# Will this change to a Trainium2 kernel pass its check?

The kernel runs 3 model parts in a row (unet, mamba780, pythia1b) on the 8 cores of one Trainium2 chip. It is written with Tile and Bass and kept as a source tree under src/, which a build step joins into one file. The check builds it, runs it in the instruction-level simulator with the race detector on, and compares the outputs with a reference. The source before the change passes.

## The change

~~~diff
--- a/src/common/kit.py
+++ b/src/common/kit.py
@@ -9,6 +9,6 @@
         self.sections = Sections(tc)
         self.stream = Stream(tc)
         nc = tc.nc
-        self.pid, self.apid, self.ppid = nc.sync.partition_id(), nc.scalar.partition_id(), nc.gpsimd.partition_id()
+        self.pid, self.apid, self.vpid = nc.sync.partition_id(), nc.scalar.partition_id(), nc.vector.partition_id()
         self.arena.pack("const", 0, *consts.PLACES)
 
--- a/src/common/warm.py
+++ b/src/common/warm.py
@@ -1,8 +1,10 @@
 def warm(k, name, count, bank=7):
+    with k.sections.open(name) as s:
+        busy(k, s, count, bank)
+def busy(k, s, count, bank=7):
     a, T = k.arena, k.nc.tensor
-    with k.sections.open(name) as s:
-        for _ in range(count):
-            ins = T.matmul(a.bank[bank][:, :], lhsT=a["ident"][:, :], rhs=a["blank"][:, :], start=True, stop=True)
-        s.pe.up(ins)
-        s.pe.owns(a["ident"], a["blank"], a.bank[bank])
+    for _ in range(count):
+        ins = T.matmul(a.bank[bank][:, :], lhsT=a["ident"][:, :], rhs=a["blank"][:, :], start=True, stop=True)
+    s.pe.up(ins)
+    s.pe.owns(a["ident"], a["blank"], a.bank[bank])
 
--- a/src/mamba/layer.py
+++ b/src/mamba/layer.py
@@ -14,17 +14,17 @@
     words = mybir.dt.int32
     gather(k.tc, (a["ma.pays"][:, :, :].bitcast(words), a["ma.pay"][:, :].bitcast(words), "R p n -> S p R n", None))
     prep.wrap(k)
-    rows.partial(k, 0, 4)
-    tail.finish(k)
+    tail.finish(k, lambda s: rows.partial(k, s, 0, 5))
+def rest(k, s, part):
+    rows.partial(k, s, *((5, 8), (8, 12))[part])
 def reduce(k):
     a = k.arena
-    rows.partial(k, 4, 9)
-    reduce_columns(k.tc, *((a[f"ma.sum{i}"][:, :], a[f"ma.part{i}"][:, :], "R p (S c) -> S p c") for i in range(3)), stream=ROWS)
+    part, total = a["ma.part"][:, :, :, :].rearrange("p s i c -> p (s i c)"), a["ma.sum"][:, :, :].rearrange("p i c -> p (i c)")
+    reduce_columns(k.tc, (total, part, "R p (S x) -> S p x"), stream=ROWS)
 def rows_out(k):
     a = k.arena
-    rows.finish(k, k.ppid)
-    gather(k.tc, *((a[f"ma.y1.{i}"][:, :], a[f"ma.y1s{i}"][:, :], "R p c -> S p (R c)", None) for i in range(3)), stream=ROWS)
+    rows.finish(k, k.vpid)
+    gather(k.tc, (a["ma.y1"][:, :, :], a["ma.y1s"][:, :, :], "R p i c -> S p i (R c)", None), stream=ROWS)
 def store(k, outs):
-    for i in range(3):
-        k.nc.sync.dma_start(out=outs[1][128 * i : 128 * i + 128, :], in_=k.arena[f"ma.y1.{i}"][:, :])
+    k.nc.sync.dma_start(out=outs[1][:, :].rearrange("(i p) c -> p i c", p=128), in_=k.arena["ma.y1"][:, :, :])
 
--- a/src/mamba/plan.py
+++ b/src/mamba/plan.py
@@ -22,6 +22,6 @@
         ("ma.res", [128, 12, 24], BF16), ("ma.mid", [128, 12, 24], F32), ("ma.tot", [128, 27], F32), ("ma.pay", [128, 342], BF16), ("ma.pays", [128, 8, 342], BF16), ("xp", [128, 16, 24], BF16),
     )
     a.pack("u", 32768, ("ma.acc", [128, VAL + 2, POS], F32))
-    a.pack("u", 32768, *((f"ma.part{i}", [128, 1536], BF16) for i in range(3)), *((f"ma.{n}{i}", [128, 192], BF16) for n in ("sum", "y1s") for i in range(3)))
-    a.pack("u", 32768 + 7680 + 5120 + 3904, *((f"ma.y1.{i}", [128, 1536], BF16) for i in range(3)))
+    a.pack("u", 32768, ("ma.part", [128, 8, 3, 192], BF16), ("ma.sum", [128, 3, 192], BF16), ("ma.y1s", [128, 3, 192], BF16))
+    a.pack("u", 32768 + 7680 + 5120 + 3904, ("ma.y1", [128, 3, 1536], BF16))
 
--- a/src/mamba/rows.py
+++ b/src/mamba/rows.py
@@ -2,37 +2,33 @@
 from concourse import mybir
 from src.mamba.config import GROUP, VAL
 ALU = mybir.AluOpType
-BANKS = (0, 1, 2, 5)
+BANKS = (1, 2, 5, 6)
 RING = len(BANKS)
-def partial(k, first, last):
+def partial(k, s, first, last):
     nc, a = k.nc, k.arena
-    T, V, A, yg, wo = nc.tensor, nc.vector, nc.scalar, a["ma.yg"], a["ma.wo"]
-    with k.sections.open(f"ma.rows{first}") as s:
-        freed = []
-        for at in range(last - first):
-            i, n = divmod(first + at, 3)
-            bank, part = a.bank[BANKS[at % RING]], a[f"ma.part{i}"]
-            if at >= RING:
-                line, count = freed[at - RING]
-                line.hold(T, count)
-            for m in range(VAL):
-                ins = T.matmul(bank[:, :], lhsT=yg[:, m, 128 * i : 128 * i + 128], rhs=wo[:, m, 512 * n : 512 * n + 512], start=m == 0, stop=m == VAL - 1)
-            e, line = (V, s.dve) if at % 2 else (A, s.act)
-            s.pe.hold(e, s.pe.up(ins))
-            freed.append((line, line.up((V.tensor_copy if at % 2 else A.copy)(out=part[:, 512 * n : 512 * n + 512], in_=bank[:, :]))))
-            line.owns(part, bank)
-            s.pe.owns(bank)
-        s.pe.owns(yg, wo)
+    T, A, yg, wo, part = nc.tensor, nc.scalar, a["ma.yg"], a["ma.wo"], a["ma.part"]
+    freed = []
+    for at in range(last - first):
+        i, n = divmod(first + at, 4)
+        bank = a.bank[BANKS[at % RING]]
+        if at >= RING:
+            s.act.hold(T, freed[at - RING])
+        for m in range(VAL):
+            ins = T.matmul(bank[:, 0:384], lhsT=yg[:, m, 128 * i : 128 * i + 128], rhs=wo[:, m, 384 * n : 384 * n + 384], start=m == 0, stop=m == VAL - 1)
+        s.pe.hold(A, s.pe.up(ins))
+        freed.append(s.act.up(A.copy(out=part[:, 2 * n : 2 * n + 2, i, :], in_=bank[:, 0:384].rearrange("p (s c) -> p s c", c=GROUP))))
+        s.act.owns(bank)
+        s.pe.owns(bank)
+    s.pe.owns(yg, wo)
+    s.act.owns(part)
 def finish(k, pid):
     nc, a = k.nc, k.arena
-    P, tot = nc.gpsimd, a["ma.tot"]
+    V, tot, total, y1s = nc.vector, a["ma.tot"], a["ma.sum"], a["ma.y1s"]
     with k.sections.open("ma.y1") as s:
         for i in range(3):
-            total, y1s, y0 = a[f"ma.sum{i}"], a[f"ma.y1s{i}"], a[f"y0.{i}"]
-            s.pool.up(P.tensor_scalar(out=total[:, :], in0=total[:, :], scalar1=tot[:, 24 + i : 25 + i], scalar2=None, op0=ALU.mult))
-            s.pool.chain(P)
-            s.pool.up(P.tensor_tensor(out=y1s[:, :], in0=total[:, :], in1=y0[:, bass.ds(pid * GROUP, GROUP)], op=ALU.add))
-            s.pool.done(y1s)
-            s.pool.owns(total, y0)
-        s.pool.owns(tot)
+            y0 = a[f"y0.{i}"]
+            s.dve.up(V.scalar_tensor_tensor(
+                out=y1s[:, i, :], in0=total[:, i, :], scalar=tot[:, 24 + i : 25 + i], in1=y0[:, bass.ds(pid * GROUP, GROUP)], op0=ALU.mult, op1=ALU.add))
+            s.dve.owns(y0)
+        s.dve.owns(tot, total, y1s)
 
--- a/src/mamba/tail.py
+++ b/src/mamba/tail.py
@@ -28,11 +28,12 @@
         s.pe.owns(y2, yg, wo, ones)
         s.dve.owns(pay)
         s.all_own(bank)
-def finish(k):
+def finish(k, fill):
     nc, a = k.nc, k.arena
     T, V, pays, tot, xp, res = nc.tensor, nc.vector, a["ma.pays"], a["ma.tot"], a["xp"], a["ma.res"]
     bank = a.bank[SUM]
     with k.sections.open("ma.finish") as s:
+        fill(s)
         preload(k, LOGS)
         for r in range(8):
             ins = T.matmul(bank[:, 0:N], lhsT=a["ident"][:, :], rhs=pays[:, r, 0:N], start=r == 0, stop=r == 7)
--- a/src/pythia/layer.py
+++ b/src/pythia/layer.py
@@ -1,7 +1,7 @@
 from src.common.exchange import gather
 from src.pythia import attend, finish, mlp, norm, qkv
-def enter(k):
-    norm.run(k)
+def enter(k, fill):
+    norm.run(k, fill)
 def project(k):
     qkv.run(k)
 def attention(k):
--- a/src/pythia/norm.py
+++ b/src/pythia/norm.py
@@ -5,7 +5,7 @@
 from src.pythia.plan import at
 ALU = mybir.AluOpType
 SUMS = 0
-def run(k):
+def run(k, fill):
     nc, a = k.nc, k.arena
     T, A, V, P, xp, ones, col = nc.tensor, nc.scalar, nc.vector, nc.gpsimd, a["xp"], a["ones"], a["py.col"]
     x2, mean, var, c, cm, ha, hm, xb = (a["py." + n] for n in ("x2", "mean", "var", "c", "cm", "ha", "hm", "xb"))
@@ -18,6 +18,7 @@
         for t in range(IN):
             ins = T.matmul(bank[:, 0:B], lhsT=ones[:, :], rhs=xp[:, t, :], start=t == 0, stop=t == IN - 1)
         s.pe.hold(V, s.pe.up(ins))
+        fill(s, 0)
         up(V.tensor_scalar_mul(mean[:, :], bank[:, 0:B], 1.0 / CH))
         s.dve.chain(V)
         up(V.tensor_tensor(out=c[:, :, :], in0=xp[:, :, :], in1=each(mean), op=ALU.subtract))
@@ -28,7 +29,9 @@
             ins = T.matmul(bank[:, B : 2 * B], lhsT=ones[:, :], rhs=x2[:, t % 12, :], start=t == 0, stop=t == IN - 1)
         s.pe.hold(A, s.pe.up(ins))
         rsqrt_act(k, s, var[:, :], bank[:, B : 2 * B], 1.0 / CH)
-        s.act.hold(V)
+        scaled = s.act.n
+        fill(s, 1)
+        s.act.hold(V, scaled)
         up(V.tensor_tensor(out=c[:, :, :], in0=c[:, :, :], in1=each(var), op=ALU.mult))
         s.dve.hold(P)
         s.pool.up(P.tensor_tensor(out=cm[:, :, :], in0=c[:, :, :], in1=over("g_m"), op=ALU.mult))
--- a/src/schedule.py
+++ b/src/schedule.py
@@ -38,28 +38,28 @@
     unet_load.queries(k, ins)
     consts.scan(k)
     unet_setup.spread(k, 7)
-    warm(k, "warm1", 10)
+    warm(k, "warm1", 14)
     unet.conv1(k)
     gate(a["un.H1b1"])
     unet_load.values(k, ins)
     unet_load.output(k, ins)
     mamba_load.steps(k, ins)
     unet_setup.columns(k)
-    mamba_setup.vectors(k, 7)
-    warm(k, "warm2", 10)
+    mamba_setup.vectors(k, 6)
+    warm(k, "warm2", 6)
     unet.conv2(k)
-    pythia_setup.vectors(k, 7)
-    warm(k, "warm3", 10)
+    pythia_setup.vectors(k, 6)
+    warm(k, "warm3", 8)
     gate(a["un.H0b1"])
     mamba_load.inputs(k, ins)
     pythia_load.keys(k, ins)
     mamba_load.outputs(k, ins)
     pythia_load.cache(k, ins)
     unet.attention(k)
-    warm(k, "warm4", 8)
+    warm(k, "warm4", 12)
     unet.finish(k)
     pythia_setup.turn_keys(k, 0, 6)
-    warm(k, "warm5", 8)
+    warm(k, "warm5", 24)
     gate(a["y0.3"])
     pythia_load.attention(k, ins)
     pythia_load.up(k, ins)
@@ -68,7 +68,7 @@
     mamba.body(k)
     pythia_load.down(k, ins)
     mamba.share(k)
-    pythia.enter(k)
+    pythia.enter(k, lambda s, part: mamba.rest(k, s, part))
     mamba.reduce(k)
     pythia.project(k)
     pythia.attention(k)
--- a/src/unet/conv.py
+++ b/src/unet/conv.py
@@ -1,5 +1,6 @@
 from concourse import mybir
 from src.common.tables import SILU, preload
+from src.common.warm import busy
 from src.unet import norm
 from src.unet.config import ROW, TAPS
 ALU = mybir.AluOpType
@@ -23,15 +24,17 @@
             for odd in (0, 1):
                 for j in range(TAPS):
                     for t in range(ROW // 2):
+                        first = residual is None and odd == j == t == 0
                         last = odd == 1 and j == TAPS - 1 and t == ROW // 2 - 1
-                        first = residual is None and odd == j == t == 0
                         ins = T.matmul(acc, lhsT=H[i // 2][odd][:, t, 128 * (i % 2) + j : 128 * (i % 2) + j + 128], rhs=w[:, j, 2 * t + odd, :], start=first, stop=last)
+                if odd == 0 and i:
+                    turn(i - 1)
             made.append(s.pe.up(ins))
             evacuate(i)
-            if i:
-                turn(i - 1)
         turn(3)
+        busy(k, s, 4)
         norm.apply(k, s, which, n, silu)
+        busy(k, s, 10)
         s.pe.owns(*H[0], *H[1], w, y, *([residual] if residual is not None else []))
         s.dve.owns(y, bias)
         for i in range(4):
~~~

## Review

This first look asks which files make up src/.

~~~text
$ wc -l src/*
    1 src/NAME
  206 src/build.py
   43 src/common/arena.py
    9 src/common/columns.py
   59 src/common/consts.py
   14 src/common/exchange.py
   13 src/common/kit.py
   17 src/common/norm.py
   45 src/common/order.py
   28 src/common/stream.py
    4 src/common/tables.py
    7 src/common/warm.py
   15 src/main.py
   12 src/mamba/config.py
   71 src/mamba/decay.py
   29 src/mamba/layer.py
   29 src/mamba/load.py
   42 src/mamba/mix.py
   26 src/mamba/plan.py
   59 src/mamba/prep.py
   78 src/mamba/project.py
   37 src/mamba/rows.py
   30 src/mamba/setup.py
   55 src/mamba/tail.py
   62 src/pythia/attend.py
    9 src/pythia/config.py
   27 src/pythia/finish.py
   16 src/pythia/layer.py
   27 src/pythia/load.py
   41 src/pythia/mlp.py
   53 src/pythia/norm.py
   32 src/pythia/plan.py
   38 src/pythia/qkv.py
   48 src/pythia/setup.py
   80 src/schedule.py
   76 src/unet/attend.py
   10 src/unet/config.py
   39 src/unet/conv.py
   35 src/unet/layer.py
   48 src/unet/load.py
   67 src/unet/norm.py
   21 src/unet/out.py
   34 src/unet/plan.py
   43 src/unet/qkv.py
   33 src/unet/setup.py
 1768 total
~~~

The listing showed 44 .py files, with src/common/order.py at 45 lines. This look asks how up, hold, chain, owns and all_own in src/common/order.py turn into semaphore counts and tile releases.

~~~text
$ cat -n src/common/order.py | sed -n '1,45p'
1	from contextlib import contextmanager
2	SETS = 6
3	LINES = ("pe", "act", "dve", "pool", "aux")
4	def views(tensors):
5	    return [t[:] for t in {t.name: t for t in tensors}.values()]
6	class Count:
7	    def __init__(self, tc, name):
8	        self.sem, self.n, self.tensors, self.early = tc.alloc_semaphore(name), 0, [], {}
9	    def up(self, ins, by=1):
10	        ins.then_inc(self.sem, by)
11	        self.n += by
12	        return self.n
13	    def hold(self, engine, n=None):
14	        n = self.n if n is None else n
15	        if n > 0:
16	            engine.wait_ge(self.sem, n)
17	    def owns(self, *tensors):
18	        self.tensors += tensors
19	    def done(self, *tensors):
20	        self.early.setdefault(self.n, []).extend(tensors)
21	    def chain(self, engine):
22	        self.hold(engine)
23	class Section:
24	    def __init__(self, counts):
25	        for c in counts:
26	            c.n, c.tensors, c.early = 0, [], {}
27	        self.pe, self.act, self.dve, self.pool, self.aux = counts
28	    def all_own(self, *tensors):
29	        for c in (self.pe, self.act, self.dve, self.pool, self.aux):
30	            if c.n:
31	                c.owns(*tensors)
32	class Sections:
33	    def __init__(self, tc):
34	        self.tc, self.turn = tc, 0
35	        self.sets = [[Count(tc, f"{line}{i}") for line in LINES] for i in range(SETS)]
36	    @contextmanager
37	    def open(self, name):
38	        counts = self.sets[self.turn % SETS]
39	        self.turn += 1
40	        done, s = {}, Section(counts)
41	        with self.tc.tile_critical(name=name, done=done):
42	            yield s
43	            for c in counts:
44	                for n, tensors in sorted({**c.early, **({c.n: c.early.get(c.n, []) + c.tensors} if c.n else {})}.items()):
45	                    done[(c.sem, n)] = views(tensors)
~~~

The last lines showed that tiles given to owns are listed at each line's final count, and those given to done at the count reached at that call. This look asks what in src/pythia/norm.py stands between fill 0 and fill 1 on PE, since the second fill restarts with banks 1, 2 and 5 and an empty freed list.

~~~text
$ cat -n src/pythia/norm.py | sed -n '1,53p'
1	from concourse import mybir
2	from src.common.norm import rsqrt_act
3	from src.common.tables import LOGS, preload
4	from src.pythia.config import B, CH, IN
5	from src.pythia.plan import at
6	ALU = mybir.AluOpType
7	SUMS = 0
8	def run(k):
9	    nc, a = k.nc, k.arena
10	    T, A, V, P, xp, ones, col = nc.tensor, nc.scalar, nc.vector, nc.gpsimd, a["xp"], a["ones"], a["py.col"]
11	    x2, mean, var, c, cm, ha, hm, xb = (a["py." + n] for n in ("x2", "mean", "var", "c", "cm", "ha", "hm", "xb"))
12	    bank = a.bank[SUMS]
13	    over = lambda n: col[:, at(n)[0] : at(n)[1]].unsqueeze(2).to_broadcast([128, IN, B])
14	    each = lambda t: t[:, :].unsqueeze(1).to_broadcast([128, IN, B])
15	    with k.sections.open("py.norm") as s:
16	        preload(k, LOGS)
17	        up = s.dve.up
18	        for t in range(IN):
19	            ins = T.matmul(bank[:, 0:B], lhsT=ones[:, :], rhs=xp[:, t, :], start=t == 0, stop=t == IN - 1)
20	        s.pe.hold(V, s.pe.up(ins))
21	        up(V.tensor_scalar_mul(mean[:, :], bank[:, 0:B], 1.0 / CH))
22	        s.dve.chain(V)
23	        up(V.tensor_tensor(out=c[:, :, :], in0=xp[:, :, :], in1=each(mean), op=ALU.subtract))
24	        s.dve.chain(V)
25	        up(V.tensor_tensor(out=x2[:, :, :], in0=c[:, 0:12, :], in1=c[:, 0:12, :], op=ALU.mult))
26	        s.dve.hold(T)
27	        for t in range(IN):
28	            ins = T.matmul(bank[:, B : 2 * B], lhsT=ones[:, :], rhs=x2[:, t % 12, :], start=t == 0, stop=t == IN - 1)
29	        s.pe.hold(A, s.pe.up(ins))
30	        rsqrt_act(k, s, var[:, :], bank[:, B : 2 * B], 1.0 / CH)
31	        s.act.hold(V)
32	        up(V.tensor_tensor(out=c[:, :, :], in0=c[:, :, :], in1=each(var), op=ALU.mult))
33	        s.dve.hold(P)
34	        s.pool.up(P.tensor_tensor(out=cm[:, :, :], in0=c[:, :, :], in1=over("g_m"), op=ALU.mult))
35	        s.pool.chain(P)
36	        s.pool.up(P.tensor_tensor(out=hm[:, :, :], in0=cm[:, :, :], in1=over("b_m"), op=ALU.add))
37	        s.dve.chain(V)
38	        up(V.tensor_tensor(out=xb[:, :, :], in0=c[:, :, :], in1=over("g_a"), op=ALU.mult))
39	        s.dve.chain(V)
40	        up(V.tensor_tensor(out=ha[:, :, :], in0=xb[:, :, :], in1=over("b_a"), op=ALU.add))
41	        s.pe.owns(xp, x2, ones, bank)
42	        s.act.owns(var, bank)
43	        s.pool.owns(col, c, cm, hm)
44	        s.dve.owns(xp, x2, mean, var, c, xb, ha, col, bank)
45	def residual(k):
46	    nc, a = k.nc, k.arena
47	    P, xb, col = nc.gpsimd, a["py.xb"], a["py.col"]
48	    over = lambda n: col[:, at(n)[0] : at(n)[1]].unsqueeze(2).to_broadcast([128, IN, B])
49	    with k.sections.open("py.residual") as s:
50	        s.pool.up(P.tensor_tensor(out=xb[:, :, :], in0=a["xp"][:, :, :], in1=over("b_o"), op=ALU.add))
51	        s.pool.chain(P)
52	        s.pool.up(P.tensor_tensor(out=xb[:, :, :], in0=xb[:, :, :], in1=over("b_down"), op=ALU.add))
53	        s.pool.owns(xb, a["xp"], col)
~~~

Lines 26 to 28 put one PE wait between the fills, and it is on the dve count, which lines 20 to 25 never tie to ACT. Hazard one: fill 1 may overwrite banks 1, 2, 5 before ACT's fill 0 copies. Hazards also: the moved turn and bank 7 in src/unet/conv.py. What do its lines wait on?

~~~text
$ cat -n src/unet/conv.py | sed -n '1,39p'
1	from concourse import mybir
2	from src.common.tables import SILU, preload
3	from src.unet import norm
4	from src.unet.config import ROW, TAPS
5	ALU = mybir.AluOpType
6	def run(k, name, H, w, bias, residual, y, which, n, silu):
7	    nc, a = k.nc, k.arena
8	    ident, T = a["ident"], nc.tensor
9	    with k.sections.open(name) as s:
10	        if silu:
11	            preload(k, SILU)
12	        made, copied = [], []
13	        def evacuate(i):
14	            s.pe.hold(nc.vector, made[i])
15	            copied.append(s.dve.up(nc.vector.tensor_tensor(out=y[:, i, :], in0=a.bank[i][:, 0:160], in1=bias[:, :], op=ALU.add)))
16	        def turn(i):
17	            s.dve.hold(T, copied[i])
18	            norm.turn(k, s, y, i)
19	        for i in range(4):
20	            acc = a.bank[i][:, 0:160]
21	            if residual is not None:
22	                T.matmul(acc, lhsT=ident[:, :], rhs=residual[:, i, :], start=True, stop=False)
23	            for odd in (0, 1):
24	                for j in range(TAPS):
25	                    for t in range(ROW // 2):
26	                        last = odd == 1 and j == TAPS - 1 and t == ROW // 2 - 1
27	                        first = residual is None and odd == j == t == 0
28	                        ins = T.matmul(acc, lhsT=H[i // 2][odd][:, t, 128 * (i % 2) + j : 128 * (i % 2) + j + 128], rhs=w[:, j, 2 * t + odd, :], start=first, stop=last)
29	            made.append(s.pe.up(ins))
30	            evacuate(i)
31	            if i:
32	                turn(i - 1)
33	        turn(3)
34	        norm.apply(k, s, which, n, silu)
35	        s.pe.owns(*H[0], *H[1], w, y, *([residual] if residual is not None else []))
36	        s.dve.owns(y, bias)
37	        for i in range(4):
38	            s.pe.owns(a.bank[i])
39	            s.dve.owns(a.bank[i])
~~~

Lines 13 to 18 show turn waiting on the dve copy and evacuate waiting on made, so the moved turn waits on an earlier piece's copy. This look asks which banks and counts norm.turn and norm.apply use, and whether added PE counts shift a wait.

~~~text
$ cat -n src/unet/norm.py | sed -n '1,67p'
1	from concourse import mybir
2	from src.common.norm import rsqrt
3	from src.common.tables import SILU, preload
4	from src.unet.config import EPS, HALF, SIDE
5	ALU = mybir.AluOpType
6	ACT = mybir.ActivationFunctionType
7	TURN, MIX = (4, 5), 6
8	def turn(k, s, src, i):
9	    nc, st = k.nc, k.arena["un.st"]
10	    s.dve.hold(nc.tensor)
11	    for j in (0, 1):
12	        half = k.arena.half(TURN[j])
13	        ins = nc.tensor.transpose(out=half[0:HALF, 128 * i : 128 * i + 128], in_=src[:, i, j::2], identity=k.arena["ident"][:, :])
14	    s.pe.hold(nc.vector, s.pe.up(ins))
15	    for j in (0, 1):
16	        s.dve.up(nc.vector.bn_stats(out=st[:, 2 * i + j, :], in_=k.arena.half(TURN[j])[0:HALF, 128 * i : 128 * i + 128]))
17	def apply(k, s, which, n, silu):
18	    nc, a = k.nc, k.arena
19	    st, mv, gm, ga, var, A, B = (a["un." + n] for n in ("st", "mv", "gm", "ga", "var", "A", "B"))
20	    gain, bias = a[f"un.g{which}"], a[f"un.b{which}"]
21	    T = [a.half(b) for b in TURN]
22	    dve, V, P = s.dve, nc.vector, nc.gpsimd
23	    dve.chain(V)
24	    dve.up(V.bn_aggr(out=mv[:, :], in_=st[:, :, :].rearrange("p a b -> p (a b)")))
25	    dve.chain(V)
26	    mean = mv[:, 0:1]
27	    dve.up(V.scalar_tensor_tensor(out=mv[:, 1:2], in0=mean, scalar=mean, in1=mv[:, 1:2], op0=ALU.mult, op1=ALU.add))
28	    dve.hold(nc.tensor)
29	    mix = a.bank[MIX]
30	    s.pe.up(nc.tensor.matmul(mix[0:HALF, 0:2], lhsT=a["gmix"][:, :], rhs=mv[:, :], start=True, stop=True))
31	    s.pe.hold(V)
32	    dve.up(V.tensor_copy(out=gm[:, :], in_=mix[0:HALF, 0:2]))
33	    dve.chain(V)
34	    mean = gm[:, 0:1]
35	    dve.up(V.scalar_tensor_tensor(out=var[:, :], in0=mean, scalar=mean, in1=gm[:, 1:2], op0=ALU.mult, op1=ALU.subtract, reverse1=True))
36	    dve.hold(P)
37	    rsqrt(k, s, var[:, :], var[:, :], EPS)
38	    dve.up(V.tensor_scalar(out=ga[:, :], in0=gain[:, :], scalar1=mean, scalar2=None, op0=ALU.mult))
39	    dve.chain(V)
40	    s.pool.hold(V)
41	    dve.up(V.tensor_scalar(out=A[:, :], in0=gain[:, :], scalar1=var[:, 0:1], scalar2=None, op0=ALU.mult))
42	    dve.up(V.scalar_tensor_tensor(out=B[:, :], in0=ga[:, :], scalar=var[:, 0:1], in1=bias[:, :], op0=ALU.mult, op1=ALU.subtract, reverse1=True))
43	    ready = dve.n
44	    dve.hold(nc.scalar, ready)
45	    for b, h in enumerate("ab"):
46	        for j in (0, 1):
47	            hs, src = a[f"un.hs{n}{h}{j}"], T[j][0:HALF, 255 * b : 255 * b + 257]
48	            out = hs[:, 1 - b : SIDE - b]
49	            if silu or j == 0:
50	                func = ACT.Silu if silu else ACT.Identity
51	                s.act.up(nc.scalar.activation(out=out, in_=src, func=func, bias=B[:, j : j + 1], scale=A[:, j : j + 1]))
52	                s.act.done(hs)
53	            else:
54	                dve.hold(V, ready)
55	                dve.up(V.tensor_scalar(out=out, in0=src, scalar1=A[:, j : j + 1], scalar2=B[:, j : j + 1], op0=ALU.mult, op1=ALU.add))
56	                dve.done(hs)
57	    s.all_own(A, B, a.bank[TURN[0]], a.bank[TURN[1]])
58	    s.pool.owns(var)
59	    dve.owns(st, mv, gm, ga, var, gain, bias, a.bank[MIX])
60	    s.pe.owns(mv, a["gmix"], a["ident"], a.bank[MIX])
61	def first(k, x, n):
62	    with k.sections.open("un.norm1") as s:
63	        preload(k, SILU)
64	        for i in range(4):
65	            turn(k, s, x, i)
66	        apply(k, s, 1, n, True)
67	        s.pe.owns(x)
~~~

Lines 7 to 32 use banks 4, 5 and 6 and wait on whole current counts, so the moved turn waits for the earlier copy and the busy counts add delay alone. This look asks whether src/mamba/tail.py's finish shares a bank or a count with its new fill.

~~~text
$ cat -n src/mamba/tail.py | sed -n '1,55p'
1	from concourse import mybir
2	from src.common.arena import F32
3	from src.common.norm import rsqrt_act
4	from src.common.tables import LOGS, preload
5	from src.mamba.config import INNER, POS, TAIL, VAL
6	ALU = mybir.AluOpType
7	PART, SUM = 3, 4
8	N = 12 * TAIL
9	SQ = TAIL + 3
10	def squares(pay):
11	    return pay.bitcast(F32)[..., N // 2 : N // 2 + SQ]
12	def partial(k):
13	    nc, a = k.nc, k.arena
14	    T, V, y2, yg, wo, ones, pay = nc.tensor, nc.vector, a["ma.y2"], a["ma.yg"], a["ma.wo"], a["ones"], a["ma.pay"]
15	    bank, last = a.bank[PART], slice(POS - TAIL, POS)
16	    with k.sections.open("ma.partial") as s:
17	        for m in range(VAL):
18	            T.matmul(bank[:, N : N + TAIL], lhsT=ones[:, :], rhs=y2[:, m, last], start=m == 0, stop=m == VAL - 1)
19	        for i in range(3):
20	            for m in range(VAL):
21	                T.matmul(bank[:, N + TAIL + i : N + TAIL + i + 1], lhsT=y2[:, m, 128 * i : 128 * i + 128], rhs=ones[:, 0:1], start=m == 0, stop=m == VAL - 1)
22	        for n in range(12):
23	            for m in range(VAL):
24	                ins = T.matmul(bank[:, TAIL * n : TAIL * n + TAIL], lhsT=wo[:, m, 128 * n : 128 * n + 128], rhs=yg[:, m, last], start=m == 0, stop=m == VAL - 1)
25	        s.pe.hold(V, s.pe.up(ins))
26	        s.dve.up(V.tensor_copy(out=pay[:, 0:N], in_=bank[:, 0:N]))
27	        s.dve.up(V.tensor_copy(out=squares(pay[:, :]), in_=bank[:, N : N + SQ]))
28	        s.pe.owns(y2, yg, wo, ones)
29	        s.dve.owns(pay)
30	        s.all_own(bank)
31	def finish(k):
32	    nc, a = k.nc, k.arena
33	    T, V, pays, tot, xp, res = nc.tensor, nc.vector, a["ma.pays"], a["ma.tot"], a["xp"], a["ma.res"]
34	    bank = a.bank[SUM]
35	    with k.sections.open("ma.finish") as s:
36	        preload(k, LOGS)
37	        for r in range(8):
38	            ins = T.matmul(bank[:, 0:N], lhsT=a["ident"][:, :], rhs=pays[:, r, 0:N], start=r == 0, stop=r == 7)
39	        s.pe.up(ins)
40	        s.dve.up(V.tensor_reduce(out=tot[:, :], in_=squares(pays[:, :, :]).rearrange("p r c -> p c r"), axis=mybir.AxisListType.X, op=ALU.add))
41	        s.dve.hold(nc.scalar)
42	        rsqrt_act(k, s, tot[:, :], tot[:, :], 1.0 / INNER)
43	        s.act.hold(V)
44	        s.pe.hold(V)
45	        sums = bank[:, 0:N].rearrange("p (n t) -> p n t", t=TAIL)
46	        scale = tot[:, 0:TAIL].unsqueeze(1).to_broadcast([128, 12, TAIL])
47	        mid = a["ma.mid"]
48	        s.dve.up(V.tensor_tensor(out=mid[:, :, :], in0=sums, in1=scale, op=ALU.mult))
49	        s.dve.chain(V)
50	        s.dve.up(V.tensor_tensor(out=xp[:, 0:12, :], in0=mid[:, :, :], in1=res[:, :, :], op=ALU.add))
51	        s.dve.chain(V)
52	        s.dve.up(V.tensor_copy(out=xp[:, 12:16, :], in_=xp[:, 0:4, :]))
53	        s.pe.owns(a["ident"])
54	        s.dve.owns(xp, mid, res)
55	        s.all_own(pays, tot, bank)
~~~

Line 34 gives ma.finish bank 4, outside the fill's 1, 2, 5 and 6, and lines 43 and 44 wait on whole counts. This look asks whether rsqrt_act in src/common/norm.py waits on or increments a count that makes scaled wrong or ties PE to ACT.

~~~text
$ cat -n src/common/norm.py | sed -n '1,17p'
1	from concourse import mybir
2	ALU = mybir.AluOpType
3	ACT = mybir.ActivationFunctionType
4	def rsqrt(k, s, out, src, eps, scale=1.0):
5	    P = k.nc.gpsimd
6	    n, w = out.shape[0], out.free_size()
7	    s.pool.up(P.tensor_scalar(out=out, in0=src, scalar1=scale, scalar2=eps, op0=ALU.mult, op1=ALU.add))
8	    s.pool.chain(P)
9	    power = k.arena["power"]
10	    s.pool.owns(power)
11	    return s.pool.up(P.tensor_tensor(out=out, in0=out, in1=power[0:n, 0:w], op=ALU.pow))
12	def rsqrt_act(k, s, out, src, scale):
13	    A, eps = k.nc.scalar, k.arena["eps5"]
14	    s.act.up(A.activation(out=out, in_=src, func=ACT.Ln, bias=eps[0 : out.shape[0], :], scale=scale))
15	    s.act.chain(A)
16	    s.act.owns(eps)
17	    return s.act.up(A.activation(out=out, in_=out, func=ACT.Exp, scale=-0.5))
~~~

Lines 12 to 17 show rsqrt_act with ACT increments and an ACT wait, so nothing there makes PE wait on ACT, and scaled is the count after Exp. This look asks where docs/ describes the race detector.

~~~text
$ grep -rnE '[Rr]ace.?(detector|detect|check)|data race|happens.before' docs
(library or docs, not printed)
~~~

docs/trainium-docs/memories/02-psum.md line 206 points to a rule by bank and quadrant. What does the rule around line 206 say about unordered PE and ACT accesses?

~~~text
$ cat -n docs/trainium-docs/memories/02-psum.md | sed -n '175,225p'
(library or docs, not printed)
~~~

The psum page says the detector raises on unordered accesses of two engines to one bank and quadrant. This look asks what docs/ says of tile_critical, whether Tile orders the instructions inside one section or leaves that to the section's own semaphores.

~~~text
$ grep -rnE tile_critical docs
(library or docs, not printed)
~~~

The docs listing points to docs/trainium-docs/programming-models/02-tile.md from line 118. What does that page require of waits inside a section?

~~~text
$ cat -n docs/trainium-docs/programming-models/02-tile.md | sed -n '112,172p'
(library or docs, not printed)
~~~

Lines 118 and 169 of the Tile page say that the body of a section gets no waits between its instructions and that the kernel must order them. That leaves the missing order between fill 0's ACT copies and fill 1's PE writes. Does the check on the changed kernel report that pair?

## Verdict

1. The change splits the row product: groups 0 to 4 enter ma.finish, groups 5 to 7 and 8 to 11 enter py.norm as two fills. Each fill calls rows.partial with an empty freed list and restarts at bank 1.
2. Before, each rows.partial had its own section, and owns released its banks, so Tile ordered the next user. Tile puts no waits between the instructions of a section body (02-tile.md lines 118, 169).
3. In py.norm, ACT copies banks 1, 2, 5 for fill 0; fill 1 writes 1, 2, 5, 6 on PE. Its four groups never reach at >= RING, so in it PE holds for nothing. Between the fills PE waits on the dve count (norm.py line 26), whose producers (lines 20 to 25) wait on PE's first sums and DVE. rsqrt_act waits on ACT alone. Nothing orders PE's write after ACT's read; the detector raises on unordered accesses of two engines to one bank and quadrant.
4. ma.finish is guarded: its fifth group waits for the first copy, and its sum is in bank 4.
5. The moved turn in conv.py waits for the dve copy and uses banks 4 and 5; busy adds PE counts in order. No fault seen.
6. The hazard of step 3 weighs most and fires.

Forecast: data race.

## The check

~~~text
tile_stack_unet_mamba780_pythia1b.py: 43 modules, 1611 lines
E   concourse.bass_interp.WorkerRaceCondition: Worker process crashed during simulation: 1 (exit code 1), 2 (exit code 1), 3 (exit code 1), 4 (exit code 1), 5 (exit code 1), 6 (exit code 1), 7 (exit code 1), 8 (exit code 1)
E   Worker 1 raised bass_rust.PsumBankConflict: PSUM bank conflict (core 0): PE WRITE(bank1) and the earlier Activation READ(bank1) both use PSUM bank 1, partitions 0-31, and nothing orders them: the earlier instruction is Activation instruction #101 and engine PE is only synchronized with Activation instructions through #100. Two engines may not access one 2048-byte PSUM bank within the same 32-partition quadrant at the same time, reads included and whether or not their bytes overlap (here partitions 0-127 on Activation and 0-127 on PE): the bank is one single-ported RAM per partition and the hardware does not arbitrate. On trn2 the NEFF runs to completion and NRT reports TRAINIUM_NC_ERROR_TYPE_PSUM_COLLISION (NRT_EXEC_COMPLETED_WITH_ERR, code 1004), a colliding read can return corrupted data and a colliding Activation or DVE write is mostly dropped; measured for every pairing of a PE write, an Activation read or write and a DVE read or write in one block, clean across quadrants and across banks. Order the two with a semaphore wait, or put them on different banks. (neuron-cc's sched
E   Prior Instruction I-2358 : ACT TensorCopy wait:S[DMAHOSTGEN1_88]>=112 out=[dt.bfloat16@timed_kernel/ma_part_229_set+1344:[[4608, 128], [576, 2], [1, 192]]] in=[dt.float32@bank1_set:[[512, 128], [1, 384]]]  update:S[act5]++1 layer=timed_kernel
E   Current Instruction I-2395 :  PE Matmult out=[dt.float32@bank1_set:[[512, 128], [1, 384]]] in=[dt.bfloat16@timed_kernel/ma_wo_196_set:[[4608, 128], [1, 384]], dt.bfloat16@timed_kernel/ma_yg_212_set+256:[[1152, 128], [1, 128]]] start_tensor_calc=True stop_tensor_calc=False tile_size=(128, 128) tile_position=(0, 0)  layer=timed_kernel
E   Prior READ AP: PhysicalAccessPattern(ap=[[512, 128], [1, 384]], offset=0, dtype=dt.float32, dynamic_ap_info=None, memref='bank1', memsetref='bank1_set', shape_register=None, bass_ap=None)
E   Current WRITE AP: PhysicalAccessPattern(ap=[[512, 128], [1, 384]], offset=0, dtype=dt.float32, dynamic_ap_info=None, memref='bank1', memsetref='bank1_set', shape_register=None, bass_ap=None)
E   Prior Instruction Traceback:
E     File "test_sim_stack_unet_mamba780_pythia1b.py", line 1161, in test_tile_stack_unet_mamba780_pythia1b
E       _rtest()
E     File "test_sim_stack_unet_mamba780_pythia1b.py", line 867, in test_tile_stack_unet_mamba780_pythia1b
E       _ret = tile_stack_unet_mamba780_pythia1b_kernel(tc, ins, outs)
E     File "src/main.py:15, in tile_stack_unet_mamba780_pythia1b_kernel
E       schedule__run(tc, ins, outs)
E     File "src/schedule.py:71, in schedule__run
E       pythia_layer__enter(k, lambda s, part: mamba_layer__rest(k, s, part))
E     File "src/pythia/layer.py:4, in pythia_layer__enter
E       pythia_norm__run(k, fill)
E     File "src/pythia/norm.py:21, in pythia_norm__run
E       fill(s, 0)
E     File "src/schedule.py:71, in <lambda>
E       pythia_layer__enter(k, lambda s, part: mamba_layer__rest(k, s, part))
E     File "src/mamba/layer.py:19, in mamba_layer__rest
E       mamba_rows__partial(k, s, *((5, 8), (8, 12))[part])
E     File "src/mamba/rows.py:19, in mamba_rows__partial
E       freed.append(s.act.up(A.copy(out=part[:, 2 * n : 2 * n + 2, i, :], in_=bank[:, 0:384].rearrange("p (s c) -> p s c", c=mamba_config__GROUP))))
E   Current Instruction Traceback:
E     File "test_sim_stack_unet_mamba780_pythia1b.py", line 1161, in test_tile_stack_unet_mamba780_pythia1b
E       _rtest()
E     File "test_sim_stack_unet_mamba780_pythia1b.py", line 867, in test_tile_stack_unet_mamba780_pythia1b
E       _ret = tile_stack_unet_mamba780_pythia1b_kernel(tc, ins, outs)
E     File "src/main.py:15, in tile_stack_unet_mamba780_pythia1b_kernel
E       schedule__run(tc, ins, outs)
E     File "src/schedule.py:71, in schedule__run
E       pythia_layer__enter(k, lambda s, part: mamba_layer__rest(k, s, part))
E     File "src/pythia/layer.py:4, in pythia_layer__enter
E       pythia_norm__run(k, fill)
E     File "src/pythia/norm.py:33, in pythia_norm__run
E       fill(s, 1)
E     File "src/schedule.py:71, in <lambda>
E       pythia_layer__enter(k, lambda s, part: mamba_layer__rest(k, s, part))
...
E       mamba_rows__partial(k, s, *((5, 8), (8, 12))[part])
E     File "src/mamba/rows.py:17, in mamba_rows__partial
E       ins = T.matmul(bank[:, 0:384], lhsT=yg[:, m, 128 * i : 128 * i + 128], rhs=wo[:, m, 384 * n : 384 * n + 384], start=m == 0, stop=m == mamba_config__VAL - 1)
E   (The other workers' errors are in this exception's `raised`, and on stderr.)
1 failed
~~~

## Finding the cause

The check reports the forecast pair: ACT's copy of group 5 out of bank 1 and PE's matmul of group 8 into it, from norm.py lines 21 and 33. This patch asks whether one PE wait on fill 0's ACT count, placed before fill 1, clears the check.

The message names the PE WRITE of bank 1 at src/mamba/rows.py line 17, reached from fill(s, 1) at src/pythia/norm.py line 33, and the ACT READ of bank 1 at rows.py line 19, reached from fill(s, 0) at norm.py line 21. The copy's offset 1344 is 2 * 576 + 192, so n = 1, i = 1, group 5; the matmul's yg offset 256 is 128 * 2, so i = 2, in fill 1. The change calls rows.partial twice in one section, and each call starts with an empty freed list at bank 1. With four groups and RING = 4, fill 1 never holds PE on ACT. The PE wait between the fills is on the dve count, which does not depend on ACT's copies, and Tile puts no waits between the instructions of a section body.

~~~diff
--- a/src/pythia/norm.py
+++ b/src/pythia/norm.py
@@ -19,6 +19,7 @@
             ins = T.matmul(bank[:, 0:B], lhsT=ones[:, :], rhs=xp[:, t, :], start=t == 0, stop=t == IN - 1)
         s.pe.hold(V, s.pe.up(ins))
         fill(s, 0)
+        copied = s.act.n
         up(V.tensor_scalar_mul(mean[:, :], bank[:, 0:B], 1.0 / CH))
         s.dve.chain(V)
         up(V.tensor_tensor(out=c[:, :, :], in0=xp[:, :, :], in1=each(mean), op=ALU.subtract))
@@ -30,6 +31,7 @@
         s.pe.hold(A, s.pe.up(ins))
         rsqrt_act(k, s, var[:, :], bank[:, B : 2 * B], 1.0 / CH)
         scaled = s.act.n
+        s.act.hold(T, copied)
         fill(s, 1)
         s.act.hold(V, scaled)
         up(V.tensor_tensor(out=c[:, :, :], in0=c[:, :, :], in1=each(var), op=ALU.mult))
~~~

PE waits for the act count 3, reached at fill 0's third copy, before fill 1 writes banks 1, 2 and 5. ACT makes those copies without waiting on fill 1, so no cycle arises. The conflict should disappear and the check likely passes.

~~~text
tile_stack_unet_mamba780_pythia1b.py: 43 modules, 1613 lines
Relative error of output 0 in the simulator: 3.511e-03
Relative error of output 1 in the simulator: 5.359e-03
Relative error of output 2 in the simulator: 5.941e-03
1 passed
~~~

The fix was run again with one part left out at a time (lines of the changed kernel):
- src/pythia/norm.py:22: needed; without it: E   NameError: name 'copied' is not defined
- src/pythia/norm.py:33: needed; without it: E   concourse.bass_interp.WorkerRaceCondition: Worker process crashed during simulation: 1 (exit code 1), 2 (exit code 1), 3 (exit code 1), 4 (exit code 1), 5 (exit code 1), 6 (exit code 1), 7 (exit c

## Why

In the changed kernel, src/pythia/norm.py calls rows.partial twice inside the one section py.norm. Each call in src/mamba/rows.py starts with an empty freed list at bank 1, and the second has four groups for four banks, so it never reaches its own hold of PE. The PE wait between the fills is on the dve count, which does not depend on ACT's copies. The check raised PsumBankConflict on bank 1; with s.act.hold(T, copied) before the second fill it passed, and without that wait WorkerRaceCondition came back.

In these runs, PE's rewrite of bank 1 after ACT's copy for rows.partial failed where, inside one section, PE waited only on the dve count in between; rewrites of ACT-copied banks held where PE waited for an act count including the copy, or where a section boundary listing the bank lay between.

Read before the verdict: src/common/order.py:1-45, src/pythia/norm.py:1-53, src/unet/conv.py:1-39, src/unet/norm.py:1-67, src/mamba/tail.py:1-55, src/common/norm.py:1-17, docs/trainium-docs/memories/02-psum.md:175-225, docs/trainium-docs/programming-models/02-tile.md:112-172.
